# Will this change to a Trainium2 kernel pass its check?

The kernel runs 3 model parts in a row (gpt2xl, stablelm, starcoder3) on the 8 cores of one Trainium2 chip. It is written with Tile and Bass and kept as a source tree under src/, which a build step joins into one file. The check builds it, runs it in the instruction-level simulator with the race detector on, and compares the outputs with a reference. The source before the change passes.

## The change

~~~diff
--- a/src/common/down.py
+++ b/src/common/down.py
@@ -2,7 +2,7 @@
 from src.common.context import BF16, F32
 def new_part(cx, width):
     cx.parts += 1
-    return cx.arena.tile("part", [128, width], BF16, cx.parts % 3)
+    return cx.arena.tile("part", [128, width], BF16, cx.parts % 2)
 def partial_rows(cx, part, hid, kt, weights, width, cut):
     for lo in range(0, width, cut):
         acc = cx.arena.bank("acc", [128, cut], F32)
--- a/src/common/stream.py
+++ b/src/common/stream.py
@@ -5,10 +5,11 @@
     def __init__(self, cx):
         self.cx, self.loads = cx, 0
         self.ring = [cx.tc.alloc_semaphore(f"stream{i}") for i in range(RING)]
-    def load(self, tile, pieces, queues=("sync",), after=None):
+    def load(self, tile, pieces, queues=("sync",), after=None, short=False):
         sem = self.ring[self.loads % RING]
         self.loads += 1
-        pieces = [p for piece in pieces for p in short_runs(*piece)]
+        if short:
+            pieces = [p for piece in pieces for p in short_runs(*piece)]
         with self.cx.tc.tile_critical(name=f"load{self.loads}", done={(sem, 16 * len(pieces)): [tile]}):
             if after is not None:
                 self.cx.nc.sync.keepalive_nop([self.cx.nc.sync.lower_ap(after)])
@@ -39,7 +40,7 @@
             pieces = []
             for index, src in sources:
                 pieces += tiled(t[(slice(None), slice(None), *index)], src[128 * lo : min(rows, 128 * hi)], min(rows, 128 * hi) - 128 * lo)
-            cx.stream.load(t, pieces, after=after)
+            cx.stream.load(t, pieces, after=after, short=True)
             self.tiles.append(t)
             self.parts += [t[:, k] for k in range(hi - lo)]
     def __getitem__(self, k):
--- a/src/gpt2xl/config.py
+++ b/src/gpt2xl/config.py
@@ -5,6 +5,7 @@
 LAST_HEAD = 24 * HEAD
 FF_OWN, FF_LOCAL = 768, 256
 TILES = TOKENS // 128
+STEPS = ((0, 1), (2, 3), (4, 5))
 CHUNKS = {"A": (0, 1), "B": (2, 3, 4, 5)}
 EPS = 1e-5
 KT = ktiles(D)
--- a/src/gpt2xl/ln1.py
+++ b/src/gpt2xl/ln1.py
@@ -1,7 +1,6 @@
 from src.common import evac, mm, norms
 from src.common.context import BF16, F32
-from src.gpt2xl.config import CHUNKS, D, EPS, KT, OWN, PIECES, ROW_CHUNKS, TILES, span
-SECOND = (2, 3, 4, 5, "own")
+from src.gpt2xl.config import D, EPS, KT, OWN, PIECES, ROW_CHUNKS, TILES
 def load(cx, st, tiles, queues=("sync",)):
     x = cx.ins["gpt2xl_x"]
     for j in tiles:
@@ -9,7 +8,7 @@
             t = st.x[j] = cx.arena.tile("xo", [96, D], BF16)
             cx.stream.load(t, [(t[OWN * i : OWN * i + OWN], x[cx.own(128 * i, OWN, OWN), :]) for i in range(TILES)], queues)
         else:
-            t = st.x[j] = cx.arena.tile("x", [128, D], BF16, j % 4)
+            t = st.x[j] = cx.arena.tile("x", [128, D], BF16, j)
             cx.stream.load(t, [(t, x[128 * j : 128 * j + 128, :])], queues)
 def start(cx, st):
     st.hT = cx.arena.tile("hT", [128, 13, 768], BF16)
@@ -23,14 +22,14 @@
         n = st.n[j] = cx.arena.tile("no" if j == "own" else "n", list(st.x[j].shape), BF16, 0 if j == "own" else j % 4)
         norms.normalize(cx, n, st.x[j], stats[i], act=i % 2 == 1)
         yield
-def columns(cx, st, name, ring):
+def columns(cx, st, js, ring):
     gain, bias = (lambda k: cx.vec("g_a", k)), (lambda k: cx.vec("b_a", k))
-    if name == "own":
+    if js == "own":
         yield from norms.rows_to_columns(cx, st.hTo, [(st.n["own"], 0)], PIECES, gain, bias, ring)
     else:
-        first, count = span(name)
-        tiles = [(st.n[j], 128 * j - first) for j in CHUNKS[name]]
-        yield from norms.rows_to_columns(cx, st.hT[:, :, first : first + count], tiles, PIECES, gain, bias, ring)
+        first = 128 * js[0]
+        tiles = [(st.n[j], 128 * j - first) for j in js]
+        yield from norms.rows_to_columns(cx, st.hT[:, :, first : first + 128 * len(js)], tiles, PIECES, gain, bias, ring)
 def residual(cx, st):
     st.xbT = cx.arena.tile("xbT", [128, 13, 96], F32)
     for g in (0, 7):
--- a/src/gpt2xl/mlp_down.py
+++ b/src/gpt2xl/mlp_down.py
@@ -17,7 +17,7 @@
     down.sum_in_columns(cx, y, local, boxes, [cx.consts.stack16] * len(js), KT)
     split_rows(lambda a, b, c: nc.vector.tensor_tensor(a, b, c, ALU.add), st.y0T[:, :, own], y, st.xd[:, :, own])
     yield
-    rows = st.rows[name] = cx.arena.tile("y0r", [n, D], BF16, 0 if name == "A" else 1 + js[0] // 2 % 2)
+    rows = st.rows[name] = cx.arena.tile("y0r" if name == "A" else "y0rB", [n, D], BF16, 0 if name == "A" else js[0] // 2 - 1)
     down.columns_to_rows(cx, rows, st.y0T[:, :, own], KT)
     for i, j in enumerate(js):
         box = st.y0[j]
--- a/src/gpt2xl/plan.py
+++ b/src/gpt2xl/plan.py
@@ -5,7 +5,7 @@
 from src.gpt2xl.config import CHUNKS, D, FF_LOCAL, FF_OWN, LAST_HEAD, QKV, own_span, span
 LN2_PHASES = {"A": ("attn", "attn"), "B": ("ob", "mlpA")}
 REGIONS = [
-    Region("x", 3200, "ln1", "qkv", 4), Region("n", 3200, "ln1", "qkv", 4), Region("xo", 3200, "ln1", "qkv"), Region("no", 3200, "ln1", "qkv"),
+    Region("x", 3200, "ln1", "qkv", 6), Region("n", 3200, "ln1", "qkv", 4), Region("xo", 3200, "ln1", "qkv"), Region("no", 3200, "ln1", "qkv"),
     Region("hT", 19968, "ln1", "qkv"), Region("hTo", 2496, "ln1", "qkv"), Region("xbT", 4992, "ln1", "ob"),
     Region("w3", 14976, "ln1", "qkv"), Region("w2", 3328, "ln1", "qkv"), Region("w24", 4992, "ln1", "qkv"), Region("wo", 41600, "ln1", "ob"),
     Region("wup", 19968, "ln1", "mlpB"), Region("wupL", 6656, "ln1", "mlpA"),
@@ -18,15 +18,15 @@
     Region("mask24", 1536, "qkv", "attn"), Region("keys24", 3072, "ln1", "qkv"), Region("tok24", 4, "ln1", "qkv"),
     Region("mixT", 2496, "ln1", "ob"), Region("h2o", 2496, "attn", "mlpA"),
     Region("hidA", 3072, "mlpA", "mlpA"), Region("hidB", 6144, "mlpB", "l3c"), Region("hidL", 384, "attn", "l3c"),
-    Region("part", 4096, "mlpA", "l3c", 3), Region("xd", 4992, "attn", "l3c"),
-    Region("y0T", 2496, "mlpA", "l3c"), Region("y0r", 3200, "mlpA", "l3c", 3),
+    Region("part", 4096, "mlpA", "l3c", 2), Region("xd", 4992, "attn", "l3c"),
+    Region("y0T", 2496, "mlpA", "l3c"), Region("y0r", 3200, "mlpA", "l3c"), Region("y0rB", 3200, "l3b", "l3c", 2),
     Region("bv", 384, "ln1", "qkv"), Region("bkv", 256, "ln1", "qkv"),
     *(Region("ln2" + c + s, n * own_span(c)[1] * 13, *LN2_PHASES[c]) for c in CHUNKS for s, n in (("_x", 4), ("_t", 4), ("_sq", 2))),
     *(Region("ln2" + c + s, 4 * own_span(c)[1], *LN2_PHASES[c]) for c in CHUNKS for s in ("_mean", "_rstd", "_bits")),
 ]
 BOXES = {"kv24": ([96, 8, 128], "ln1", "attn"), "mix": ([128, 8, QKV], "ln1", "ob"), "h2A": ([128, 8, 13, 32], "ln1", "mlpA")}
 MIDDLE_BOXES = {"h2B": ([128, 8, 13, 64], "ob", "mlpB"), **{f"part{j}": ([128, D], "ob", "mlpA") for j in (0, 1)},
-                **{f"y0_{j}": ([128, D], "ob", "l3c") for j in (0, 1)}}
+                "y0_0": ([128, D], "ob", "l3a"), "y0_1": ([128, D], "ob", "l2n")}
 LATE_BOXES = {f"part{j}": ([128, D], "l3a", "l3c") for j in range(2, 6)}
 PUSHES, MIDDLE_PUSHES, LATE_PUSHES = 1 + 6 + 1, 1 + 2 + 2, 8
 def early_vectors(cx):
--- a/src/gpt2xl/qkv.py
+++ b/src/gpt2xl/qkv.py
@@ -1,6 +1,6 @@
 from src.common import evac, mm
 from src.common.context import ALU, BF16, F32
-from src.gpt2xl.config import CHUNKS, KP, QKV, span
+from src.gpt2xl.config import KP, QKV
 def start(cx, st):
     nc = cx.nc
     st.q01, st.q2, *st.k = (cx.arena.tile("qk", [128, 768], BF16, i) for i in range(5))
@@ -15,8 +15,8 @@
     yield
 def scaled(cx, out, in_, bias):
     cx.nc.vector.tensor_scalar(out, in_, bias, 0.125, ALU.add, ALU.mult)
-def chunk(cx, st, name):
-    first, count = span(name)
+def chunk(cx, st, js):
+    first, count = 128 * js[0], 128 * len(js)
     cols, w, v = slice(first, first + count), st.w3, cx.vec
     lhs = {"q01": lambda k: w[k][:, 0, 0:128], "k01": lambda k: w[k][:, 1, 0:128], "q2": lambda k: st.w2[:, k, :]}
     for m, at in lhs.items():
@@ -31,7 +31,7 @@
             scaled(cx, st.q2[0:64, cols], acc[0:64], v("q2")[0:64])
             evac.shift(cx, st.k[2][0:64, cols], acc[64:128], v("q2")[64:128], act=True)
         yield
-    for j in CHUNKS[name]:
+    for j in js:
         acc = cx.arena.bank("acc", [128, QKV], F32)
         mm.accumulate(cx, acc, [(st.hT[:, k, 128 * j : 128 * j + 128], w[k][:, 2, :]) for k, _ in KP])
         cx.nc.vector.tensor_tensor(st.v[:, j, :], acc, st.bv, ALU.add)
--- a/src/schedule.py
+++ b/src/schedule.py
@@ -7,11 +7,11 @@
 from src.common.stream import Stream
 from src.common.weave import by_hand, chain, run as run_stages, weave
 from src.gpt2xl import attention, head24, ln1, ln2, mlp_down, mlp_up, oproj, plan, qkv
-from src.gpt2xl.config import D
+from src.gpt2xl.config import D, STEPS
 from src.stablelm import down as down2, gate_up, norm as norm2, output as output2, plan as plan2
 from src.stablelm.config import D as D2
 from src.starcoder3 import cache, mix, norm as norm3, oproj as oproj3, plan as plan3, qkv as qkv3, scores
-PHASES = ["ln1", "qkv", "attn", "ob", "mlpA", "mlpB", "l2a", "l2b", "l3a", "l3b", "l3c"]
+PHASES = ["ln1", "qkv", "attn", "ob", "mlpA", "mlpB", "l2n", "l2a", "l2b", "l3a", "l3b", "l3c"]
 RINGS = {"acc": [(0, 1), (1, 1)], "tr": [(2, 1)], "mix": [(3, 1)], "wide": [(4, 2), (6, 2)], "half": [(4, 1), (6, 1)],
          "quad": [(4, 1), (5, 1), (6, 1), (7, 1)], "triple": [(4, 3)], "pair": [(0, 2)]}
 BOXES2 = plan2.BOXES | plan3.EARLY_BOXES
@@ -32,13 +32,18 @@
         layers(cx)
 def layers(cx):
     nc = cx.nc
-    st, st2, st3 = SimpleNamespace(x={}, x2={}, hid={}, sums={}, mix={}, rows={}), SimpleNamespace(wgu=[]), SimpleNamespace()
+    st, st2, st3 = SimpleNamespace(x={}, x2={}, hid={}, sums={}, mix={}, rows={}), SimpleNamespace(wgu=[], parts=[]), SimpleNamespace()
     ln1.load(cx, st, (0, 1))
     cx.consts, cx.vec = Consts(cx), Vectors()
     vectors = [cx.vec.load(cx, "vec0", plan.early_vectors(cx), "scalar")]
     plan.small_loads(cx, st)
     plan.qkv_loads(cx, st)
-    ln1.load(cx, st, (2, 3))
+    ln1.load(cx, st, (2, 3, 4, 5))
+    ln1.load(cx, st, ("own",), ("scalar",))
+    vectors += [cx.vec.load(cx, f"vec{i + 1}", v(cx), "scalar") for i, v in enumerate((plan.late_vectors, plan2.vectors, plan3.vectors))]
+    plan.last_head_loads(cx, st)
+    plan.o_loads(cx, st)
+    plan.up_loads(cx, st)
     ln1.start(cx, st)
     cx.ex = Exchange(cx)
     cx.ex.open(tiles(cx, plan.BOXES), plan.PUSHES)
@@ -46,25 +51,7 @@
     oproj.start(cx, st)
     head24.start(cx, st)
     with by_hand(cx):
-        run_stages(ln1.statistics(cx, st, (0, 1), 0))
-        cx.vec.turn(cx, vectors[0])
-        ln1.load(cx, st, (4, 5, "own"))
-        plan.last_head_loads(cx, st)
-        vectors += [cx.vec.load(cx, f"vec{i + 1}", v(cx), "sync") for i, v in enumerate((plan.late_vectors, plan2.vectors, plan3.vectors))]
-        plan.o_loads(cx, st)
-        plan.up_loads(cx, st)
-        run_stages(ln1.columns(cx, st, "A", "quad"), qkv.third_head(cx, st))
-        second = ln1.statistics(cx, st, ln1.SECOND, 2)
-        weave(qkv.chunk(cx, st, "A"), second)
-        weave(chain(ln1.columns(cx, st, "B", "acc"), ln1.columns(cx, st, "own", "acc")), attention.tiles(cx, st, (0, 1)))
-        weave(qkv.chunk(cx, st, "B"), chain(head24.project(cx, st), ln1.residual(cx, st)))
-        for v in vectors[1:]:
-            cx.vec.turn(cx, v)
-        plan.down_loads(cx, st)
-        ln2.start(cx, st)
-        mlp_up.start(cx, st)
-        weave(attention.tiles(cx, st, (2, 3, 4, 5)), chain(head24.attend(cx, st), oproj.chunk(cx, st, "A"), ln2.chunk(cx, st, "A")))
-        run_stages(mlp_up.local(cx, st, "A"))
+        first_half(cx, st, st2, st3, vectors)
         gathered = nc.dram_tensor("y0_gathered", [4, 128, D], BF16)
         gathered1 = nc.dram_tensor("y1_gathered", [2, 128, D2], BF16)
         cx.ex.open(tiles(cx, plan.MIDDLE_BOXES), plan.MIDDLE_PUSHES)
@@ -77,22 +64,45 @@
         weave(mlp_up.chunk(cx, st, "B"), mlp_down.finish(cx, st, "A", (0, 1)))
         plan2.gate_up_loads(cx, st2, (2, 3), after=st.y0[1])
         plan2.down_loads(cx, st2)
-        plan3.qkv_loads(cx, st3)
+        plan3.query_loads(cx, st3)
         cx.ex.open(tiles(cx, BOXES2), plan2.PUSHES + plan3.EARLY_PUSHES)
         run_stages(norm2.run(cx, st2, st.y0), gate_up.run(cx, st2))
-        plan3.value_loads(cx, st3)
+        plan3.key_loads(cx, st3)
         qkv3.rotation(cx, st3)
         cache.start(cx, st3)
         run_stages(down2.run(cx, st2, ("spec16", "spec8")))
-        run_stages(cache.run(cx, st3))
+        plan3.value_loads(cx, st3, after=cx.ex.boxes["spec8"])
         plan3.o_loads(cx, st3)
         cx.ex.open(tiles(cx, BOXES3) | {"y0_rest": gathered[:], "y1_gathered": gathered1[:]}, plan.LATE_PUSHES + plan2.LATE_PUSHES + plan3.PUSHES)
-        weave(chain(norm3.run(cx, st3, st.y0[0]), qkv3.run(cx, st3)), mlp_down.tile(cx, st, "B", 2))
-        weave(chain(norm3.residual(cx, st3), scores.queries(cx, st3), scores.new_keys(cx, st3), scores.run(cx, st3)), mlp_down.tile(cx, st, "B", 3))
-        weave(mix.run(cx, st3), chain(mlp_down.finish(cx, st, "B", (2, 3)), mlp_down.tile(cx, st, "B", 4)))
-        weave(chain(mix.columns(cx, st3), oproj3.run(cx, st3)), chain(mlp_down.tile(cx, st, "B", 5), output2.run(cx, st2, st.rows["A"])))
-        run_stages(mlp_down.finish(cx, st, "B", (4, 5)))
+        third_layer(cx, st, st2, st3)
     cx.ex.close()
+def first_half(cx, st, st2, st3, vectors):
+    a, b, c = STEPS
+    run_stages(ln1.statistics(cx, st, a, 0))
+    cx.vec.turn(cx, vectors[0])
+    run_stages(ln1.columns(cx, st, a, "quad"), qkv.third_head(cx, st))
+    weave(qkv.chunk(cx, st, a), ln1.statistics(cx, st, b, 2))
+    run_stages(ln1.columns(cx, st, b, "acc"))
+    weave(qkv.chunk(cx, st, b), (attention.tiles(cx, st, a), 2), ln1.statistics(cx, st, c, 4))
+    run_stages(ln1.columns(cx, st, c, "acc"))
+    weave(qkv.chunk(cx, st, c), (attention.tiles(cx, st, b), 2), ln1.statistics(cx, st, ("own",), 6))
+    plan.down_loads(cx, st)
+    plan3.key_value_loads(cx, st3)
+    for v in vectors[1:]:
+        cx.vec.turn(cx, v)
+    ln2.start(cx, st)
+    mlp_up.start(cx, st)
+    head = chain(ln1.columns(cx, st, "own", "acc"), head24.project(cx, st), ln1.residual(cx, st), head24.attend(cx, st))
+    weave(attention.tiles(cx, st, c), (chain(head, oproj.chunk(cx, st, "A"), ln2.chunk(cx, st, "A")), 2))
+    run_stages(mlp_up.local(cx, st, "A"))
+def third_layer(cx, st, st2, st3):
+    weave(norm3.run(cx, st3, st.y0[0]), cache.run(cx, st3))
+    weave(qkv3.run(cx, st3), mlp_down.tile(cx, st, "B", 2))
+    weave(chain(norm3.residual(cx, st3), scores.queries(cx, st3), scores.new_keys(cx, st3), scores.run(cx, st3)),
+          chain(output2.run(cx, st2, st.rows["A"]), mlp_down.tile(cx, st, "B", 3)))
+    weave(mix.run(cx, st3), chain(mlp_down.finish(cx, st, "B", (2, 3)), mlp_down.tile(cx, st, "B", 4)))
+    weave(chain(mix.columns(cx, st3), oproj3.run(cx, st3)), mlp_down.tile(cx, st, "B", 5))
+    run_stages(mlp_down.finish(cx, st, "B", (4, 5)))
 def tiles(cx, boxes):
     return {n: cx.arena.tile("box_" + n, s, BF16) for n, (s, _, _) in boxes.items()}
 def shape_bytes(shape):
--- a/src/stablelm/config.py
+++ b/src/stablelm/config.py
@@ -11,4 +11,6 @@
     if m < 12:
         return [(128 * m, 128, 0)]
     return [(1536, 64, 0), (0, 64, 64)] if m == 12 else [(128 * m - Y0, 128, 0)]
+GATE, TAIL, UP = 0, FF_OWN, FF_OWN + 64
+WIDTH = UP + FF_OWN
 
--- a/src/stablelm/gate_up.py
+++ b/src/stablelm/gate_up.py
@@ -1,17 +1,19 @@
 from src.common import mm
 from src.common.context import ACT, ALU, BF16, F32
-from src.stablelm.config import FF_OWN, TOKENS
+from src.stablelm.config import FF_OWN, GATE, TAIL, TOKENS, UP
 def run(cx, st):
     nc = cx.nc
     st.hid = cx.arena.tile("hid2", [128, 6, 256], BF16)
     nc.gpsimd.memset(st.hid[:, :, TOKENS:], 0.0)
+    for t in st.parts:
+        nc.vector.tensor_copy(t[:, :, TAIL : TAIL + 64], t[:, :, UP + FF_OWN - 64 :])
     project = lambda out, col: mm.accumulate(cx, out, [(st.wgu[k][:, col : col + 128], st.hT[:, k, :]) for k in range(16)])
     for m in range(6):
         both = m < 5
         acc = cx.arena.bank("acc", [128, 2, TOKENS], F32)
-        project(acc[:, 0], 128 * m)
+        project(acc[:, 0], GATE + 128 * m)
         if both:
-            project(acc[:, 1], FF_OWN + 64 + 128 * m)
+            project(acc[:, 1], UP + 128 * m)
         rows = slice(0, 128 if both else 64)
         up = acc[:, 1] if both else acc[64:128, 0]
         act = cx.arena.tile("silu", [128, TOKENS], F32, m % 2)
--- a/src/stablelm/plan.py
+++ b/src/stablelm/plan.py
@@ -1,33 +1,31 @@
 from src.common.arena import Region
 from src.common.context import BF16
 from src.common.stream import Weights, tiled
-from src.stablelm.config import D, FF_OWN, Y0
+from src.stablelm.config import D, FF_OWN, GATE, UP, WIDTH, Y0
 EIGHT = ("core_a", "core_b", "hbm")
 SHARDS = {"stablelm_w_gate": (None, EIGHT), "stablelm_w_up": (None, EIGHT), "stablelm_w_down": (EIGHT, None)}
 REGIONS = [
-    Region("wgu", 16 * 1408 * 2, "mlpA", "l2a"), Region("wdn2", 6 * D * 2, "mlpA", "l2b"),
-    Region("n2", 3200, "l2a", "l2a", 2), Region("h2T", 16 * 192 * 2, "l2a", "l2a"),
+    Region("wgu", 16 * WIDTH * 2, "mlpA", "l2a"), Region("wdn2", 6 * D * 2, "mlpA", "l2b"),
+    Region("n2", 3200, "l2n", "l2n", 2), Region("h2T", 16 * 192 * 2, "l2n", "l2a"),
     Region("silu", 768, "l2a", "l2a", 2), Region("hid2", 6 * 256 * 2, "l2a", "l2b"),
-    Region("y1T", 1024, "l3c", "l3c"), Region("y1r", 4096, "l3c", "l3c"),
+    Region("y1T", 1024, "l3b", "l3c"), Region("y1r", 4096, "l3b", "l3c"),
 ]
-BOXES = {"d2_0": ([128, D], "l2a", "l3c"), "d2_1": ([128, D], "l2a", "l3c")}
+BOXES = {"d2_0": ([128, D], "l2n", "l3c"), "d2_1": ([128, D], "l2n", "l3c")}
 PUSHES, LATE_PUSHES = 2, 2
 def vectors(cx):
     return [(n + "2", [(0, 0, v[:Y0]), (25, 0, v[Y0 + 384 :]), (26, 0, v[Y0 : Y0 + 384])]) for n in "gb" for v in [cx.ins[f"stablelm_{n}_m"]]]
 def gate_up_loads(cx, st, parts, after=None):
-    ins, half, row_bytes = cx.ins, FF_OWN, 2 * 2 * FF_OWN
-    columns = [("w_gate", 0, half, 0), ("w_up", half - 64, half, half), ("w_up", 0, half - 64, half + 64)]
     for lo, hi in ((4 * p, 4 * p + 4) for p in parts):
-        t = cx.arena.tile("wgu", [128, hi - lo, 2 * half], BF16, at=lo * row_bytes)
+        t = cx.arena.tile("wgu", [128, hi - lo, WIDTH], BF16, at=lo * WIDTH * 2)
         pieces = []
-        for name, a, b, at in columns:
-            w, out = ins["stablelm_" + name], slice(at, at + b - a)
+        for name, at in (("w_gate", GATE), ("w_up", UP)):
+            w, out = cx.ins["stablelm_" + name], slice(at, at + FF_OWN)
             if lo < 12:
-                pieces += tiled(t[:, :, out], w[128 * lo : 128 * hi, a:b], 128 * (hi - lo))
+                pieces += tiled(t[:, :, out], w[128 * lo : 128 * hi], 128 * (hi - lo))
             else:
-                pieces += [(t[0:64, 0, out], w[1536:Y0, a:b]), (t[64:128, 0, out], w[Y0 + 384 :, a:b])]
-                pieces += tiled(t[:, 1:4, out], w[Y0 : Y0 + 384, a:b], 384)
-        cx.stream.load(t, pieces, after=after)
+                pieces += [(t[0:64, 0, out], w[1536:Y0]), (t[64:128, 0, out], w[Y0 + 384 :])] + tiled(t[:, 1:4, out], w[Y0 : Y0 + 384], 384)
+        cx.stream.load(t, pieces, after=after, short=True)
+        st.parts.append(t)
         st.wgu += [t[:, k] for k in range(hi - lo)]
 def down_loads(cx, st):
     st.wdn = Weights(cx, "wdn2", [D], [((), cx.ins["stablelm_w_down"][:, :])], FF_OWN, (3,), pad=False)
--- a/src/starcoder3/cache.py
+++ b/src/starcoder3/cache.py
@@ -1,13 +1,11 @@
 from src.common import evac, mm
 from src.common.context import BF16
-from src.starcoder3.plan import cache_pieces
-from src.starcoder3.config import BLOCKS, HEAD, KEYS, PAIRS, PAST
+from src.starcoder3.config import BLOCKS, KEYS, PAIRS, PAST
 def start(cx, st):
     st.kT = cx.arena.tile("kT3", [128, PAIRS, KEYS], BF16)
 def run(cx, st):
     for i in range(PAIRS):
-        k = cx.arena.tile("kn", [128, BLOCKS, HEAD], BF16, i % 2)
-        cx.stream.load(k, cache_pieces(k, cx.ins["starcoder3_k_past"], i))
+        k = st.kn[i]
         turned = cx.arena.bank("wide", [128, BLOCKS, 128], BF16)
         for b in range(BLOCKS):
             mm.transpose(cx, turned[:, b, :], k[:, b, :])
--- a/src/starcoder3/plan.py
+++ b/src/starcoder3/plan.py
@@ -7,9 +7,9 @@
     "w_q": (None, EIGHT), "b_q": (EIGHT,), "w_k": (None, EIGHT), "b_k": (EIGHT,), "w_v": (None, EIGHT), "b_v": (EIGHT,),
     "k_past": (EIGHT, None, None, None), "v_past": (EIGHT, None, None, None), "w_o": (None, EIGHT), "b_o": (EIGHT,)}.items()}
 REGIONS = [
-    Region("wq3", 24 * OWN_COLS * 2, "l2a", "l3a"), Region("wkv3", 24 * 64 * 2, "l2a", "l3a"), Region("wo3", 24 * OWN_COLS * 2, "l3a", "l3c"),
-    Region("kn", BLOCKS * 128 * 2, "l2b", "l2b", 2), Region("kT3", PAIRS * KEYS * 2, "l2b", "l3b"), Region("v3", BLOCKS * 128 * 2, "l2b", "l3c", PAIRS),
-    Region("rot", 256, "l2b", "l3b"), Region("sgn", 4, "l2b", "l2b"), Region("bo3", OWN_COLS * 2, "l2b", "l3b"),
+    Region("wq3", 24 * OWN_COLS * 2, "l2a", "l3a"), Region("wkv3", 24 * 64 * 2, "attn", "l3a"), Region("wo3", 24 * OWN_COLS * 2, "l3a", "l3c"),
+    Region("kn", BLOCKS * 128 * 2, "l2b", "l3a", 6), Region("kT3", PAIRS * KEYS * 2, "l2b", "l3b"), Region("v3", BLOCKS * 128 * 2, "l2b", "l3c", PAIRS),
+    Region("rot", 256, "l2b", "l3b"), Region("sgn", 4, "l2b", "l3a"), Region("bo3", OWN_COLS * 2, "l2b", "l3b"),
     Region("x3T", 768, "l3a", "l3b"), Region("h3T", 1152, "l3a", "l3a"), Region("x3r", D * 2, "l3b", "l3b"), Region("x3o", OWN_COLS * 4, "l3b", "l3c"),
     *(Region("ln3" + n, size, "l3a", "l3a") for n, size in (("_c", 1536), ("_sq", 768), ("_t", 1536), ("_mean", 96), ("_rstd", 96), ("_bits", 96))),
     Region("q3T", 3 * TOKENS * 2, "l3a", "l3a"), Region("kv3T", TOKENS * 2, "l3a", "l3a"), Region("q3r", 448 * 2, "l3a", "l3b"),
@@ -17,7 +17,7 @@
     Region("p3", KEYS * 2, "l3b", "l3c", 2), Region("pt3", BLOCKS * 128 * 2, "l3c", "l3c", 2), Region("ptl", 256, "l3c", "l3c", 2),
     Region("mix3", 144, "l3c", "l3c"), Region("mix3r", OWN_COLS * 2, "l3c", "l3c"), Region("m3T", 24 * TOKENS * 2, "l3c", "l3c"), Region("y2o", OWN_COLS * 2, "l3c", "l3c"),
 ]
-EARLY_BOXES = {"spec16": ([128, Y1], "l2a", "l3a"), "spec8": ([64, Y1], "l2a", "l3a")}
+EARLY_BOXES = {"spec16": ([128, Y1], "l2n", "l3a"), "spec8": ([64, Y1], "l2n", "l3a")}
 BOXES = {"q3": ([24, OWN_COLS], "l3a", "l3b"), "kv3": ([1, 3, 2, 8, 32], "l3a", "l3c"), "m3": ([24, 8, OWN_COLS], "l3a", "l3c"),
          "y2": ([24, 8, OWN_COLS], "l3a", "l3c")}
 EARLY_PUSHES, PUSHES = 2, 2 + 1 + 1
@@ -25,17 +25,22 @@
     v = {k[11:]: a for k, a in cx.ins.items() if k.startswith("starcoder3_")}
     return [("g3", [(0, 0, v["g_a"])]), ("b3", [(0, 0, v["b_a"])]), ("bq3", [(0, 0, v["b_q"])]), ("bkv3", [(0, 0, v["b_k"]), (0, 32, v["b_v"])]),
             *((n, [(0, 0, v[n][0]), (1, 0, v[n][0])]) for n in ("cos", "sin"))]
-def qkv_loads(cx, st):
+def query_loads(cx, st):
+    st.wq = Weights(cx, "wq3", [OWN_COLS], [((), cx.ins["starcoder3_w_q"][:, :])], D, (12,))
+def key_value_loads(cx, st):
     ins = cx.ins
-    st.wq = Weights(cx, "wq3", [OWN_COLS], [((), ins["starcoder3_w_q"][:, :])], D, (12,))
     st.wkv = Weights(cx, "wkv3", [2, 32], [((i,), ins["starcoder3_" + n][:, :]) for i, n in enumerate(("w_k", "w_v"))], D)
 def cache_pieces(dst, cache, i):
     src = cache[i // 2, i % 2].rearrange("(p b) e -> p b e", b=BLOCKS)
     return [(dst[:, a:b], src[:, a:b]) for a, b in ((0, 4), (4, 8), (8, 11))]
-def value_loads(cx, st):
+def key_loads(cx, st):
+    st.kn = [cx.arena.tile("kn", [128, BLOCKS, HEAD], BF16, i) for i in range(PAIRS)]
+    for i, k in enumerate(st.kn):
+        cx.stream.load(k, cache_pieces(k, cx.ins["starcoder3_k_past"], i))
+def value_loads(cx, st, after):
     st.v = [cx.arena.tile("v3", [128, BLOCKS, HEAD], BF16, i) for i in range(PAIRS)]
     for i in range(PAIRS):
-        cx.stream.load(st.v[i], cache_pieces(st.v[i], cx.ins["starcoder3_v_past"], i))
+        cx.stream.load(st.v[i], cache_pieces(st.v[i], cx.ins["starcoder3_v_past"], i), after=after if i == 0 else None)
     st.bo = cx.arena.tile("bo3", [TOKENS, OWN_COLS], BF16)
     cx.stream.load(st.bo, [(st.bo, cx.ins["starcoder3_b_o"][:].partition_broadcast(TOKENS))])
 def o_loads(cx, st):
~~~

## Review

The diff moves many Region lifetimes in src/gpt2xl/plan.py, src/stablelm/plan.py and src/starcoder3/plan.py and inserts the phase l2n. Where are Region and the arena defined, and which lines use tile, bank, at= and after=?

~~~text
$ grep -rnE 'Region\(|arena\.|PHASES|class |def tile|at=|after=' src/common
src/common/down.py:5:    return cx.arena.tile("part", [128, width], BF16, cx.parts % 3)
src/common/down.py:8:        acc = cx.arena.bank("acc", [128, cut], F32)
src/common/down.py:22:    turned = cx.arena.bank("wide", [n, out.shape[1]], BF16)
src/common/arena.py:6:class Region:
src/common/arena.py:40:class Arena:
src/common/arena.py:47:    def tile(self, name, shape, dtype, slot=0, at=0):
src/common/stream.py:4:class Stream:
src/common/stream.py:8:    def load(self, tile, pieces, queues=("sync",), after=None):
src/common/stream.py:24:def tiled(dst, src, n):
src/common/stream.py:28:class Weights:
src/common/stream.py:29:    def __init__(self, cx, region, shape, sources, rows, cuts=(), pad=True, after=None):
src/common/stream.py:36:            t = cx.arena.tile(region, [128, hi - lo, *shape], BF16, at=lo * size)
src/common/stream.py:42:            cx.stream.load(t, pieces, after=after)
src/common/consts.py:4:class Consts:
src/common/consts.py:7:        self.ones = arena.tile("ones", [128, 128], BF16)
src/common/consts.py:9:        self.ident = arena.tile("ident", [128, 128], BF16)
src/common/consts.py:11:        zeros = arena.tile("causal", [128, 128], BF16)
src/common/consts.py:18:        out = cx.arena.tile(name, [8 * a, a], BF16)
src/common/consts.py:22:class Vectors:
src/common/consts.py:26:        rows = cx.arena.tile(region + "_rows", [128, 64], BF16)
src/common/consts.py:46:        turned = cx.arena.bank("tr", [128, n // 2], F32)
src/common/consts.py:49:        table = cx.arena.tile(region, [128, n // 2], F32)
src/common/exchange.py:2:class Exchange:
src/common/context.py:5:class Context:
src/common/norms.py:5:    bits = cx.arena.tile(region, shape, I32, slot)
src/common/norms.py:16:    mv = cx.arena.tile("ln_mv", [p, n, 2], F32, slot)
src/common/norms.py:21:        stats = cx.arena.tile("ln_stats", [rows, len(chunks), 6], F32, slot + i)
src/common/norms.py:26:    var = cx.arena.tile("ln_var", [p, n], F32, slot)
src/common/norms.py:28:    rstd = cx.arena.tile("ln_rstd", [p, n], F32, slot)
src/common/norms.py:35:        low = cx.arena.tile("ln_low", [x.shape[0], 1], F32, cx.lows % 7)
src/common/norms.py:48:        turned = cx.arena.bank(ring, [128, len(ks), tokens], BF16)
src/common/norms.py:66:        parts = [arena.tile(names + "_t", [128, kx, n], BF16, at=at) for at in (0, 2 * kx * n)]
src/common/norms.py:70:    total = arena.bank("acc", [128, n], F32)
src/common/norms.py:72:    mean = arena.tile(names + "_mean", [128, n], F32)
src/common/norms.py:76:    square = arena.tile(names + "_sq", [128, kx, n], BF16)
src/common/norms.py:79:    var = arena.bank("acc", [128, n], F32)
src/common/norms.py:82:    rstd = arena.tile(names + "_rstd", [128, n], F32)
src/common/norms.py:92:        scaled = arena.tile(names + "_t", shape, F32)
~~~

The grep shows Region at src/common/arena.py line 6, Arena at line 40 and tile at line 47, while Weights in src/common/stream.py line 36 passes at=. How are regions placed, and which overlaps does the arena hand to the scheduler when a new tile is taken?

~~~text
$ cat -n src/common/arena.py | sed -n '1,75p'
1	import random
2	from dataclasses import dataclass
3	PARTITION_BYTES = 212_480
4	BANK_BYTES = 2048
5	@dataclass(frozen=True)
6	class Region:
7	    name: str
8	    bytes: int
9	    first: str
10	    last: str
11	    slots: int = 1
12	    @property
13	    def span(self):
14	        return -(-self.bytes // 32) * 32 * self.slots
15	def place(regions, live, rank):
16	    placed, offsets, top = [], {}, 0
17	    for r in sorted(regions, key=rank):
18	        a, b = live[r.name]
19	        at = 0
20	        for lo, hi, first, last in placed:
21	            if first <= b and a <= last and lo < at + r.span:
22	                at = max(at, hi)
23	        offsets[r.name] = at
24	        top = max(top, at + r.span)
25	        placed.append((at, at + r.span, a, b))
26	        placed.sort()
27	    return offsets, top
28	def fit(regions, phases, tries=400):
29	    live = {r.name: (phases.index(r.first), phases.index(r.last)) for r in regions}
30	    best = None
31	    for seed in range(tries):
32	        shake = random.Random(seed)
33	        weight = {r.name: r.span * (1 + (seed > 0) * shake.uniform(-0.6, 0.6)) for r in regions}
34	        offsets, top = place(regions, live, lambda r: (-weight[r.name], r.name))
35	        if best is None or top < best[1]:
36	            best = offsets, top
37	        if top <= PARTITION_BYTES:
38	            return best
39	    raise AssertionError(f"SBUF plan needs {best[1]} bytes per partition")
40	class Arena:
41	    def __init__(self, tc, stack, regions, phases, rings):
42	        self.regions = {r.name: r for r in regions}
43	        self.offsets, self.top = fit(regions, phases)
44	        self.sbuf = stack.enter_context(tc.sbuf_pool(name="arena", bufs=1))
45	        self.psum = stack.enter_context(tc.psum_pool(name="banks", bufs=1))
46	        self.rings, self.turn, self.made = rings, dict.fromkeys(rings, 0), 0
47	    def tile(self, name, shape, dtype, slot=0, at=0):
48	        r = self.regions[name]
49	        size = dtype_bytes(dtype)
50	        for n in shape[1:]:
51	            size *= n
52	        assert at + size <= r.bytes and slot < r.slots, (name, shape, at + size, r.bytes)
53	        self.made += 1
54	        where = self.offsets[name] + slot * (r.span // r.slots) + at
55	        return self.sbuf.tile(list(shape), dtype, offset=where, name=f"{name}_{self.made}", tag=f"{name}_{self.made}")
56	    def bank(self, ring, shape, dtype):
57	        runs = self.rings[ring]
58	        first, count = runs[self.turn[ring] % len(runs)]
59	        self.turn[ring] += 1
60	        size = dtype_bytes(dtype)
61	        for n in shape[1:]:
62	            size *= n
63	        assert size <= count * BANK_BYTES, (ring, shape)
64	        self.made += 1
65	        return self.psum.tile(list(shape), dtype, offset=first * BANK_BYTES, name=f"{ring}_{self.made}", tag=f"{ring}_{self.made}")
66	def dtype_bytes(dtype):
67	    return 4 if "32" in str(dtype) else 2
~~~

src/common/arena.py lines 15 to 27 let regions share bytes when their phase ranges are disjoint, and line 52 asserts slot below the region's slots. Nothing in Arena itself orders tiles; that is left to the pool, still unread. Statistics in the diff now start at slots 0, 2, 4 and 6. What does src/schedule.py set for the shared regions, and in what program order do the old phases run?

~~~text
$ cat -n src/schedule.py | sed -n '1,80p'
1	from contextlib import ExitStack
2	from types import SimpleNamespace
3	from src.common.arena import Arena, Region
4	from src.common.consts import Consts, Vectors
5	from src.common.context import BF16, Context
6	from src.common.exchange import Exchange
7	from src.common.stream import Stream
8	from src.common.weave import by_hand, chain, run as run_stages, weave
9	from src.gpt2xl import attention, head24, ln1, ln2, mlp_down, mlp_up, oproj, plan, qkv
10	from src.gpt2xl.config import D
11	from src.stablelm import down as down2, gate_up, norm as norm2, output as output2, plan as plan2
12	from src.stablelm.config import D as D2
13	from src.starcoder3 import cache, mix, norm as norm3, oproj as oproj3, plan as plan3, qkv as qkv3, scores
14	PHASES = ["ln1", "qkv", "attn", "ob", "mlpA", "mlpB", "l2a", "l2b", "l3a", "l3b", "l3c"]
15	RINGS = {"acc": [(0, 1), (1, 1)], "tr": [(2, 1)], "mix": [(3, 1)], "wide": [(4, 2), (6, 2)], "half": [(4, 1), (6, 1)],
16	         "quad": [(4, 1), (5, 1), (6, 1), (7, 1)], "triple": [(4, 3)], "pair": [(0, 2)]}
17	BOXES2 = plan2.BOXES | plan3.EARLY_BOXES
18	BOXES3 = plan.LATE_BOXES | plan3.BOXES
19	ALL_BOXES = plan.BOXES | plan.MIDDLE_BOXES | BOXES2 | BOXES3
20	COMMON = [
21	    Region("ones", 256, "ln1", "l3c"), Region("ident", 256, "ln1", "l3c"), Region("causal", 256, "ln1", "attn"),
22	    Region("stack16", 32, "ln1", "l3c"), Region("stack8", 32, "ln1", "l3c"), *(Region(f"vec{i}", 256, "ln1", "l3c") for i in range(4)), *(Region(f"vec{i}_rows", 128, "ln1", "qkv") for i in range(4)),
23	    Region("ln_stats", 120, "ln1", "l2a", 7), *(Region("ln_" + n, 64, "ln1", "l2a", 7) for n in ("mv", "rstd", "bits", "var", "low")),
24	]
25	def run(tc, ins, outs):
26	    cx = Context(tc, ins, outs)
27	    cx.core, cx.parts, cx.lows = tc.nc.partition_id(), 0, 0
28	    with ExitStack() as stack:
29	        boxes = [Region("box_" + n, shape_bytes(s), a, b) for n, (s, a, b) in ALL_BOXES.items()]
30	        cx.arena = Arena(tc, stack, COMMON + plan.REGIONS + plan2.REGIONS + plan3.REGIONS + boxes, PHASES, RINGS)
31	        cx.stream = Stream(cx)
32	        layers(cx)
33	def layers(cx):
34	    nc = cx.nc
35	    st, st2, st3 = SimpleNamespace(x={}, x2={}, hid={}, sums={}, mix={}, rows={}), SimpleNamespace(wgu=[]), SimpleNamespace()
36	    ln1.load(cx, st, (0, 1))
37	    cx.consts, cx.vec = Consts(cx), Vectors()
38	    vectors = [cx.vec.load(cx, "vec0", plan.early_vectors(cx), "scalar")]
39	    plan.small_loads(cx, st)
40	    plan.qkv_loads(cx, st)
41	    ln1.load(cx, st, (2, 3))
42	    ln1.start(cx, st)
43	    cx.ex = Exchange(cx)
44	    cx.ex.open(tiles(cx, plan.BOXES), plan.PUSHES)
45	    qkv.start(cx, st)
46	    oproj.start(cx, st)
47	    head24.start(cx, st)
48	    with by_hand(cx):
49	        run_stages(ln1.statistics(cx, st, (0, 1), 0))
50	        cx.vec.turn(cx, vectors[0])
51	        ln1.load(cx, st, (4, 5, "own"))
52	        plan.last_head_loads(cx, st)
53	        vectors += [cx.vec.load(cx, f"vec{i + 1}", v(cx), "sync") for i, v in enumerate((plan.late_vectors, plan2.vectors, plan3.vectors))]
54	        plan.o_loads(cx, st)
55	        plan.up_loads(cx, st)
56	        run_stages(ln1.columns(cx, st, "A", "quad"), qkv.third_head(cx, st))
57	        second = ln1.statistics(cx, st, ln1.SECOND, 2)
58	        weave(qkv.chunk(cx, st, "A"), second)
59	        weave(chain(ln1.columns(cx, st, "B", "acc"), ln1.columns(cx, st, "own", "acc")), attention.tiles(cx, st, (0, 1)))
60	        weave(qkv.chunk(cx, st, "B"), chain(head24.project(cx, st), ln1.residual(cx, st)))
61	        for v in vectors[1:]:
62	            cx.vec.turn(cx, v)
63	        plan.down_loads(cx, st)
64	        ln2.start(cx, st)
65	        mlp_up.start(cx, st)
66	        weave(attention.tiles(cx, st, (2, 3, 4, 5)), chain(head24.attend(cx, st), oproj.chunk(cx, st, "A"), ln2.chunk(cx, st, "A")))
67	        run_stages(mlp_up.local(cx, st, "A"))
68	        gathered = nc.dram_tensor("y0_gathered", [4, 128, D], BF16)
69	        gathered1 = nc.dram_tensor("y1_gathered", [2, 128, D2], BF16)
70	        cx.ex.open(tiles(cx, plan.MIDDLE_BOXES), plan.MIDDLE_PUSHES)
71	        st.y0 = {j: cx.ex.boxes[f"y0_{j}"] if j < 2 else gathered[j - 2] for j in range(6)}
72	        run_stages(oproj.chunk(cx, st, "B"))
73	        plan2.gate_up_loads(cx, st2, (0, 1))
74	        weave(mlp_up.chunk(cx, st, "A"), (ln2.chunk(cx, st, "B"), 2))
75	        st.y0T = cx.arena.tile("y0T", [128, 13, 96], BF16)
76	        run_stages(mlp_down.tile(cx, st, "A", 0), mlp_down.tile(cx, st, "A", 1), mlp_up.local(cx, st, "B"))
77	        weave(mlp_up.chunk(cx, st, "B"), mlp_down.finish(cx, st, "A", (0, 1)))
78	        plan2.gate_up_loads(cx, st2, (2, 3), after=st.y0[1])
79	        plan2.down_loads(cx, st2)
80	        plan3.qkv_loads(cx, st3)
~~~

src/common/arena.py lines 15 to 27 share bytes between disjoint phases, and the diff gives norm2 the new phase l2n for n2 and h2T. Which tiles does src/stablelm/norm.py take, and from which boxes does it read?

~~~text
$ cat -n src/stablelm/norm.py | sed -n '1,40p'
1	from src.common import norms
2	from src.common.context import BF16
3	from src.stablelm.config import EPS, PIECES, REPEATS, ROW_CHUNKS, TOKENS, Y0
4	def run(cx, st, y0):
5	    tiles = []
6	    x = [y0[0], y0[1][:64]]
7	    stats = yield from norms.row_stats(cx, x, ROW_CHUNKS, EPS, 0)
8	    for j, s in enumerate(stats):
9	        n = cx.arena.tile("n2", [x[j].shape[0], Y0], BF16, j)
10	        norms.normalize(cx, n, x[j], s, act=j == 1)
11	        tiles.append((n, 128 * j))
12	    yield
13	    st.hT = cx.arena.tile("h2T", [128, 16, TOKENS], BF16)
14	    yield from norms.rows_to_columns(cx, st.hT, tiles, PIECES, lambda k: cx.vec("g2", k), lambda k: cx.vec("b2", k), "quad", REPEATS)
~~~

src/schedule.py ends at line 80 of what was printed; src/stablelm/norm.py lines 6 to 13 read y0[1] and take n2 and h2T. The diff takes wq3 (first phase l2a) before that run, while n2 and y0_1 end at l2n, so these may share bytes. Head24.project and ln1.residual also move behind loads whose regions begin at attn. What spans and lives do the gpt2xl regions have?

~~~text
$ cat -n src/gpt2xl/plan.py | sed -n '1,80p'
1	import numpy as np
2	from src.common.arena import Region
3	from src.common.context import BF16, F32
4	from src.common.stream import Weights
5	from src.gpt2xl.config import CHUNKS, D, FF_LOCAL, FF_OWN, LAST_HEAD, QKV, own_span, span
6	LN2_PHASES = {"A": ("attn", "attn"), "B": ("ob", "mlpA")}
7	REGIONS = [
8	    Region("x", 3200, "ln1", "qkv", 4), Region("n", 3200, "ln1", "qkv", 4), Region("xo", 3200, "ln1", "qkv"), Region("no", 3200, "ln1", "qkv"),
9	    Region("hT", 19968, "ln1", "qkv"), Region("hTo", 2496, "ln1", "qkv"), Region("xbT", 4992, "ln1", "ob"),
10	    Region("w3", 14976, "ln1", "qkv"), Region("w2", 3328, "ln1", "qkv"), Region("w24", 4992, "ln1", "qkv"), Region("wo", 41600, "ln1", "ob"),
11	    Region("wup", 19968, "ln1", "mlpB"), Region("wupL", 6656, "ln1", "mlpA"),
12	    Region("wdn", 19200, "attn", "l3c"), Region("wdnL", 6400, "attn", "l3c"),
13	    Region("qk", 1536, "ln1", "attn", 5), Region("v", 2304, "ln1", "attn"),
14	    Region("p", 1536, "qkv", "attn", 3), Region("pt", 1536, "qkv", "attn", 3), Region("mixr", 384, "qkv", "attn", 2),
15	    Region("small", 32, "ln1", "l3c", 9),
16	    Region("p24", 1536, "attn", "attn"), Region("pt24", 1536, "attn", "attn"),
17	    Region("kvr", 256, "qkv", "attn"), Region("q24", 192, "ln1", "attn"), Region("k24", 1536, "ln1", "attn"),
18	    Region("mask24", 1536, "qkv", "attn"), Region("keys24", 3072, "ln1", "qkv"), Region("tok24", 4, "ln1", "qkv"),
19	    Region("mixT", 2496, "ln1", "ob"), Region("h2o", 2496, "attn", "mlpA"),
20	    Region("hidA", 3072, "mlpA", "mlpA"), Region("hidB", 6144, "mlpB", "l3c"), Region("hidL", 384, "attn", "l3c"),
21	    Region("part", 4096, "mlpA", "l3c", 3), Region("xd", 4992, "attn", "l3c"),
22	    Region("y0T", 2496, "mlpA", "l3c"), Region("y0r", 3200, "mlpA", "l3c", 3),
23	    Region("bv", 384, "ln1", "qkv"), Region("bkv", 256, "ln1", "qkv"),
24	    *(Region("ln2" + c + s, n * own_span(c)[1] * 13, *LN2_PHASES[c]) for c in CHUNKS for s, n in (("_x", 4), ("_t", 4), ("_sq", 2))),
25	    *(Region("ln2" + c + s, 4 * own_span(c)[1], *LN2_PHASES[c]) for c in CHUNKS for s in ("_mean", "_rstd", "_bits")),
26	]
27	BOXES = {"kv24": ([96, 8, 128], "ln1", "attn"), "mix": ([128, 8, QKV], "ln1", "ob"), "h2A": ([128, 8, 13, 32], "ln1", "mlpA")}
28	MIDDLE_BOXES = {"h2B": ([128, 8, 13, 64], "ob", "mlpB"), **{f"part{j}": ([128, D], "ob", "mlpA") for j in (0, 1)},
29	                **{f"y0_{j}": ([128, D], "ob", "l3c") for j in (0, 1)}}
30	LATE_BOXES = {f"part{j}": ([128, D], "l3a", "l3c") for j in range(2, 6)}
31	PUSHES, MIDDLE_PUSHES, LATE_PUSHES = 1 + 6 + 1, 1 + 2 + 2, 8
32	def early_vectors(cx):
33	    v = {k[7:]: a for k, a in cx.ins.items() if k.startswith("gpt2xl_")}
34	    q, k = v["b_q"], v["b_k"]
35	    return [("g_a", [(0, 0, v["g_a"])]), ("b_a", [(0, 0, v["b_a"])]), ("q01", [(0, 0, q[cx.own(0, QKV, 128)])]), ("k01", [(0, 0, k[cx.own(0, QKV, 128)])]),
36	            ("q2", [(0, 0, q[cx.own(128, QKV, 64)]), (1, 0, k[cx.own(128, QKV, 64)])]), ("q24", [(0, 0, q[LAST_HEAD:])]), ("b_o", [(0, 0, v["b_o"])])]
37	def late_vectors(cx):
38	    v = {k[7:]: a for k, a in cx.ins.items() if k.startswith("gpt2xl_")}
39	    return [*((n, [(0, 0, v[n])]) for n in ("g_m", "b_m", "b_down")), ("b_up", [(0, 0, v["b_up"][cx.own(0, FF_OWN, FF_OWN)])]),
40	            ("b_upL", [(0, 0, v["b_up"][8 * FF_OWN :])])]
41	def small_loads(cx, st):
42	    ins, load = cx.ins, cx.stream.load
43	    st.bv = cx.arena.tile("bv", [128, QKV], BF16)
44	    load(st.bv, [(st.bv, ins["gpt2xl_b_v"][cx.own(0, QKV, QKV)].partition_broadcast(128))], ("scalar",))
45	    st.bkv = cx.arena.tile("bkv", [96, 2, 64], BF16)
46	    load(st.bkv, [(st.bkv[:, i], ins["gpt2xl_" + n][LAST_HEAD:].partition_broadcast(96)) for i, n in enumerate(("b_k", "b_v"))], ("scalar",))
47	    numbers = np.array([[128 * j + 16 * c + a for j in range(6) for a in range(16)] for c in range(8)], np.float32)
48	    table = cx.nc.inline_tensor(numbers, "own_tokens")
49	    st.tok24 = cx.arena.tile("tok24", [96, 1], F32)
50	    load(st.tok24, [(st.tok24, table[cx.own(0, 1, 1), :].rearrange("o p -> p o"))], ("scalar",))
51	def qkv_loads(cx, st):
52	    names, ins = ("w_q", "w_k", "w_v"), cx.ins
53	    st.w3 = Weights(cx, "w3", [3, QKV], [((i,), ins["gpt2xl_" + n][:, cx.own(0, QKV, QKV)]) for i, n in enumerate(names)], D, (6,))
54	def last_head_loads(cx, st):
55	    names, ins = ("w_q", "w_k", "w_v"), cx.ins
56	    st.w24 = Weights(cx, "w24", [3, 64], [((i,), ins["gpt2xl_" + n][:, LAST_HEAD:]) for i, n in enumerate(names)], D)
57	def o_loads(cx, st):
58	    st.wo = Weights(cx, "wo", [D], [((), cx.ins["gpt2xl_w_o"])], D, (3, 6, 9))
59	def up_loads(cx, st):
60	    up = cx.ins["gpt2xl_w_up"]
61	    st.wup = Weights(cx, "wup", [FF_OWN], [((), up[:, cx.own(0, FF_OWN, FF_OWN)])], D, (6,))
62	    st.wupL = Weights(cx, "wupL", [FF_LOCAL], [((), up[:, 8 * FF_OWN :])], D)
63	def down_loads(cx, st):
64	    down = cx.ins["gpt2xl_w_down"]
65	    st.wdn = Weights(cx, "wdn", [D], [((), down[cx.own(0, FF_OWN, FF_OWN), :])], FF_OWN, (3,))
66	    st.wdnL = Weights(cx, "wdnL", [D], [((), down[8 * FF_OWN :, :])], FF_LOCAL)
~~~

Some sizes in src/starcoder3/plan.py and src/stablelm/plan.py use names. What values do the constants D, OWN_COLS, BLOCKS, PAIRS, KEYS, TOKENS, Y1 and HEAD have?

~~~text
$ grep -rnE '^[A-Z0-9_, ]+ = [^\[]|def (shape_bytes|own_span|span|ktiles)|Region\(|^    return|^BOXES|_BOXES' src
src/main.py:5:    return {**stablelm_plan.SHARDS, **starcoder3_plan.SHARDS}
src/starcoder3/config.py:1:TOKENS, D, OWN_COLS, Y1 = 24, 3072, 384, 2048
src/starcoder3/config.py:2:SEQS, PAST, HEAD, GROUP = 3, 1408, 128, 12
src/starcoder3/config.py:3:KEYS = PAST + 1
src/starcoder3/config.py:4:BLOCKS = PAST // 128
src/starcoder3/config.py:5:PAIRS = 2 * SEQS
src/starcoder3/config.py:6:EPS, SCALE = 1e-5, 0.088388348
src/starcoder3/config.py:8:ROUNDS = ((0, 1, 2, 3), (4, 5))
src/starcoder3/plan.py:5:EIGHT = ("core_a", "core_b", "hbm")
src/starcoder3/plan.py:6:SHARDS = {"starcoder3_" + n: s for n, s in {
src/starcoder3/plan.py:10:    Region("wq3", 24 * OWN_COLS * 2, "l2a", "l3a"), Region("wkv3", 24 * 64 * 2, "l2a", "l3a"), Region("wo3", 24 * OWN_COLS * 2, "l3a", "l3c"),
src/starcoder3/plan.py:11:    Region("kn", BLOCKS * 128 * 2, "l2b", "l2b", 2), Region("kT3", PAIRS * KEYS * 2, "l2b", "l3b"), Region("v3", BLOCKS * 128 * 2, "l2b", "l3c", PAIRS),
src/starcoder3/plan.py:12:    Region("rot", 256, "l2b", "l3b"), Region("sgn", 4, "l2b", "l2b"), Region("bo3", OWN_COLS * 2, "l2b", "l3b"),
src/starcoder3/plan.py:13:    Region("x3T", 768, "l3a", "l3b"), Region("h3T", 1152, "l3a", "l3a"), Region("x3r", D * 2, "l3b", "l3b"), Region("x3o", OWN_COLS * 4, "l3b", "l3c"),
src/starcoder3/plan.py:14:    *(Region("ln3" + n, size, "l3a", "l3a") for n, size in (("_c", 1536), ("_sq", 768), ("_t", 1536), ("_mean", 96), ("_rstd", 96), ("_bits", 96))),
src/starcoder3/plan.py:15:    Region("q3T", 3 * TOKENS * 2, "l3a", "l3a"), Region("kv3T", TOKENS * 2, "l3a", "l3a"), Region("q3r", 448 * 2, "l3a", "l3b"),
src/starcoder3/plan.py:16:    Region("qp", PAIRS * 32 * 2, "l3b", "l3b"), Region("kn3", PAIRS * 2, "l3b", "l3b"),
src/starcoder3/plan.py:17:    Region("p3", KEYS * 2, "l3b", "l3c", 2), Region("pt3", BLOCKS * 128 * 2, "l3c", "l3c", 2), Region("ptl", 256, "l3c", "l3c", 2),
src/starcoder3/plan.py:18:    Region("mix3", 144, "l3c", "l3c"), Region("mix3r", OWN_COLS * 2, "l3c", "l3c"), Region("m3T", 24 * TOKENS * 2, "l3c", "l3c"), Region("y2o", OWN_COLS * 2, "l3c", "l3c"),
src/starcoder3/plan.py:20:EARLY_BOXES = {"spec16": ([128, Y1], "l2a", "l3a"), "spec8": ([64, Y1], "l2a", "l3a")}
src/starcoder3/plan.py:21:BOXES = {"q3": ([24, OWN_COLS], "l3a", "l3b"), "kv3": ([1, 3, 2, 8, 32], "l3a", "l3c"), "m3": ([24, 8, OWN_COLS], "l3a", "l3c"),
src/starcoder3/plan.py:23:EARLY_PUSHES, PUSHES = 2, 2 + 1 + 1
src/starcoder3/plan.py:26:    return [("g3", [(0, 0, v["g_a"])]), ("b3", [(0, 0, v["b_a"])]), ("bq3", [(0, 0, v["b_q"])]), ("bkv3", [(0, 0, v["b_k"]), (0, 32, v["b_v"])]),
src/starcoder3/plan.py:34:    return [(dst[:, a:b], src[:, a:b]) for a, b in ((0, 4), (4, 8), (8, 11))]
src/schedule.py:15:RINGS = {"acc": [(0, 1), (1, 1)], "tr": [(2, 1)], "mix": [(3, 1)], "wide": [(4, 2), (6, 2)], "half": [(4, 1), (6, 1)],
src/schedule.py:17:BOXES2 = plan2.BOXES | plan3.EARLY_BOXES
src/schedule.py:18:BOXES3 = plan.LATE_BOXES | plan3.BOXES
src/schedule.py:19:ALL_BOXES = plan.BOXES | plan.MIDDLE_BOXES | BOXES2 | BOXES3
src/schedule.py:21:    Region("ones", 256, "ln1", "l3c"), Region("ident", 256, "ln1", "l3c"), Region("causal", 256, "ln1", "attn"),
src/schedule.py:22:    Region("stack16", 32, "ln1", "l3c"), Region("stack8", 32, "ln1", "l3c"), *(Region(f"vec{i}", 256, "ln1", "l3c") for i in range(4)), *(Region(f"vec{i}_rows", 128, "ln1", "qkv") for i in range(4)),
src/schedule.py:23:    Region("ln_stats", 120, "ln1", "l2a", 7), *(Region("ln_" + n, 64, "ln1", "l2a", 7) for n in ("mv", "rstd", "bits", "var", "low")),
src/schedule.py:29:        boxes = [Region("box_" + n, shape_bytes(s), a, b) for n, (s, a, b) in ALL_BOXES.items()]
src/schedule.py:70:        cx.ex.open(tiles(cx, plan.MIDDLE_BOXES), plan.MIDDLE_PUSHES)
src/schedule.py:97:    return {n: cx.arena.tile("box_" + n, s, BF16) for n, (s, _, _) in boxes.items()}
src/schedule.py:98:def shape_bytes(shape):
src/schedule.py:102:    return size
src/common/down.py:5:    return cx.arena.tile("part", [128, width], BF16, cx.parts % 3)
src/common/arena.py:3:PARTITION_BYTES = 212_480
src/common/arena.py:4:BANK_BYTES = 2048
src/common/arena.py:13:    def span(self):
(122 lines in all)
~~~

src/common/arena.py line 55 hands a fixed offset to sbuf.tile. Which library files and lines describe offset=, overlapping tiles and their release?

~~~text
$ grep -rnE 'overlap.*(tile|offset|pool|slot|release)|(tile|release|offset).*overlap' docs
(library or docs, not printed)
~~~

The docs grep pointed to docs/trainium-docs/programming-models/02-tile.md line 48 on hand-placed tiles; src/gpt2xl/plan.py line 29 shows y0_1 lived to l3c before the change. What happens when an older overlapping tile, such as one sharing bytes with wq3, is still read by code that comes after the newer tile's first write?

~~~text
$ cat -n docs/trainium-docs/programming-models/02-tile.md | sed -n '44,72p'
(library or docs, not printed)
~~~

Which sources load or create the qkv-ended tiles and the attn-first ones, and where are hTo, no, xo, w24, keys24, tok24, bkv and y0[1] used, to see who still reads after a later tile is taken?

~~~text
$ grep -rnE 'hTo|w24|keys24|"no"|tok24|bkv|st\.x\[|y0\[|st\.y0\b|arena\.tile\("(ln2|q24|p24|pt24|mask24|kvr|xd|h2o|hidL)' src
src/starcoder3/norm.py:8:    residual = lambda m: [(y0[0:48, col : col + n], c.ident[0:48, 1:48:2], slice(base, base + n)) for col, n, base in y0_columns(m)]
src/starcoder3/norm.py:21:        mm.transpose(cx, turned[:, col : col + n], st.x[:, m, :])
src/starcoder3/plan.py:26:    return [("g3", [(0, 0, v["g_a"])]), ("b3", [(0, 0, v["b_a"])]), ("bq3", [(0, 0, v["b_q"])]), ("bkv3", [(0, 0, v["b_k"]), (0, 32, v["b_v"])]),
src/starcoder3/qkv.py:22:    evac.shift(cx, kvT, acc[0:64, 3], cx.vec("bkv3")[0:64])
src/schedule.py:71:        st.y0 = {j: cx.ex.boxes[f"y0_{j}"] if j < 2 else gathered[j - 2] for j in range(6)}
src/schedule.py:78:        plan2.gate_up_loads(cx, st2, (2, 3), after=st.y0[1])
src/schedule.py:82:        run_stages(norm2.run(cx, st2, st.y0), gate_up.run(cx, st2))
src/schedule.py:90:        weave(chain(norm3.run(cx, st3, st.y0[0]), qkv3.run(cx, st3)), mlp_down.tile(cx, st, "B", 2))
src/gpt2xl/ln2.py:5:    st.xd = cx.arena.tile("xd", [128, 13, 96], F32)
src/gpt2xl/ln2.py:6:    st.h2o = cx.arena.tile("h2o", [128, 13 * 96], BF16)
src/gpt2xl/head24.py:7:    st.q24 = cx.arena.tile("q24", [128, 96], BF16)
src/gpt2xl/head24.py:11:    st.keys24 = cx.arena.tile("keys24", [96, 768], F32)
src/gpt2xl/head24.py:12:    cx.nc.gpsimd.iota(st.keys24, [[16, 8], [128, 6], [1, 16]], base=0, channel_multiplier=0, allow_small_or_imprecise_dtypes=True)
src/gpt2xl/head24.py:14:    w = st.w24
src/gpt2xl/head24.py:16:    mm.accumulate(cx, acc, [(st.hTo[:, k, :], w[k][:, 1:3, :]) for k, _ in KP])
src/gpt2xl/head24.py:17:    rows = cx.arena.tile("kvr", [96, 2, 64], BF16)
src/gpt2xl/head24.py:18:    cx.nc.vector.tensor_tensor(rows, acc, st.bkv, ALU.add)
src/gpt2xl/head24.py:21:    mm.accumulate(cx, acc, [(w[k][:, 0, :], st.hTo[:, k, :]) for k, _ in KP])
src/gpt2xl/head24.py:23:    st.mask24 = cx.arena.tile("mask24", [96, 768], BF16)
src/gpt2xl/head24.py:24:    cx.nc.vector.tensor_scalar(st.mask24, st.keys24, st.tok24, MASKED, ALU.is_gt, ALU.mult)
src/gpt2xl/head24.py:38:    p = cx.arena.tile("p24", [96, 768], BF16)
src/gpt2xl/head24.py:44:    pt = cx.arena.tile("pt24", [96, 8, 96], BF16)
src/gpt2xl/plan.py:8:    Region("x", 3200, "ln1", "qkv", 4), Region("n", 3200, "ln1", "qkv", 4), Region("xo", 3200, "ln1", "qkv"), Region("no", 3200, "ln1", "qkv"),
src/gpt2xl/plan.py:9:    Region("hT", 19968, "ln1", "qkv"), Region("hTo", 2496, "ln1", "qkv"), Region("xbT", 4992, "ln1", "ob"),
src/gpt2xl/plan.py:10:    Region("w3", 14976, "ln1", "qkv"), Region("w2", 3328, "ln1", "qkv"), Region("w24", 4992, "ln1", "qkv"), Region("wo", 41600, "ln1", "ob"),
src/gpt2xl/plan.py:18:    Region("mask24", 1536, "qkv", "attn"), Region("keys24", 3072, "ln1", "qkv"), Region("tok24", 4, "ln1", "qkv"),
src/gpt2xl/plan.py:23:    Region("bv", 384, "ln1", "qkv"), Region("bkv", 256, "ln1", "qkv"),
src/gpt2xl/plan.py:45:    st.bkv = cx.arena.tile("bkv", [96, 2, 64], BF16)
src/gpt2xl/plan.py:46:    load(st.bkv, [(st.bkv[:, i], ins["gpt2xl_" + n][LAST_HEAD:].partition_broadcast(96)) for i, n in enumerate(("b_k", "b_v"))], ("scalar",))
src/gpt2xl/plan.py:49:    st.tok24 = cx.arena.tile("tok24", [96, 1], F32)
src/gpt2xl/plan.py:50:    load(st.tok24, [(st.tok24, table[cx.own(0, 1, 1), :].rearrange("o p -> p o"))], ("scalar",))
src/gpt2xl/plan.py:56:    st.w24 = Weights(cx, "w24", [3, 64], [((i,), ins["gpt2xl_" + n][:, LAST_HEAD:]) for i, n in enumerate(names)], D)
src/gpt2xl/mlp_down.py:23:        box = st.y0[j]
src/gpt2xl/mlp_up.py:6:    st.hidL = cx.arena.tile("hidL", [128, 2, 96], BF16)
src/gpt2xl/ln1.py:9:            t = st.x[j] = cx.arena.tile("xo", [96, D], BF16)
src/gpt2xl/ln1.py:12:            t = st.x[j] = cx.arena.tile("x", [128, D], BF16, j % 4)
src/gpt2xl/ln1.py:16:    st.hTo = cx.arena.tile("hTo", [128, 13, 96], BF16)
src/gpt2xl/ln1.py:17:    for t in (st.hT, st.hTo):
src/gpt2xl/ln1.py:21:    stats = yield from norms.row_stats(cx, [st.x[j] for j in tiles], ROW_CHUNKS, EPS, slot)
src/gpt2xl/ln1.py:23:        n = st.n[j] = cx.arena.tile("no" if j == "own" else "n", list(st.x[j].shape), BF16, 0 if j == "own" else j % 4)
(45 lines in all)
~~~

Line 48 of the Tile page says of tiles placed with offset= that the first write to such a tile is held back until every tile written earlier on its bytes has been used for the last time. The grep above showed xd and h2o at src/gpt2xl/ln2.py lines 5 and 6, and hidL at src/gpt2xl/mlp_up.py line 6. Which lines read wq and wkv, which engines memset tiles, and what are stablelm's FF_OWN and D?

~~~text
$ grep -rnE 'st\.wq\b|st\.wkv|memset|def start|FF_OWN,? .*=|^TOKENS|^Y0|^D,|^QKV|^HEAD|D = |"hidL"|def own_span|def normalize|def rows_to_columns' src
src/starcoder3/config.py:1:TOKENS, D, OWN_COLS, Y1 = 24, 3072, 384, 2048
src/starcoder3/plan.py:30:    st.wq = Weights(cx, "wq3", [OWN_COLS], [((), ins["starcoder3_w_q"][:, :])], D, (12,))
src/starcoder3/plan.py:31:    st.wkv = Weights(cx, "wkv3", [2, 32], [((i,), ins["starcoder3_" + n][:, :]) for i, n in enumerate(("w_k", "w_v"))], D)
src/starcoder3/cache.py:5:def start(cx, st):
src/starcoder3/scores.py:9:    cx.nc.gpsimd.memset(st.qp, 0.0)
src/starcoder3/qkv.py:18:        mm.accumulate(cx, acc[:, h], [(st.wq[k][:, HEAD * h : HEAD * h + HEAD], st.h[:, k, :]) for k in range(24)])
src/starcoder3/qkv.py:21:    mm.accumulate(cx, acc[0:64, 3], [(st.wkv[k].rearrange("p i c -> p (i c)"), st.h[:, k, :]) for k in range(24)])
src/common/stream.py:38:                cx.nc.gpsimd.memset(t[rows % 128 :, hi - lo - 1], 0.0)
src/common/weave.py:2:ORDERED = {mybir.EngineType.PE, mybir.EngineType.Activation, mybir.EngineType.DVE}
src/common/consts.py:3:MASKED = -1e30
src/common/consts.py:8:        nc.vector.memset(self.ones, 1.0)
src/common/consts.py:12:        nc.vector.memset(zeros, 0.0)
src/common/consts.py:27:        cx.nc.vector.memset(rows, 0.0)
src/common/norms.py:18:        nc.gpsimd.memset(mv, 1.0)
src/common/norms.py:32:def normalize(cx, out, x, stats, act=False):
src/common/norms.py:41:def rows_to_columns(cx, out, tiles, pieces, gain, bias, ring, reuse=()):
src/build.py:155:LOADED = {}
src/gpt2xl/config.py:2:TOKENS, D, HEAD, FF = 768, 1600, 64, 6400
src/gpt2xl/config.py:3:HEADS_OWN, OWN = 3, 16
src/gpt2xl/config.py:4:QKV = HEADS_OWN * HEAD
src/gpt2xl/config.py:5:LAST_HEAD = 24 * HEAD
src/gpt2xl/config.py:6:FF_OWN, FF_LOCAL = 768, 256
src/gpt2xl/config.py:18:def own_span(chunk):
src/gpt2xl/ln2.py:4:def start(cx, st):
src/gpt2xl/head24.py:6:def start(cx, st):
src/gpt2xl/head24.py:8:    cx.nc.gpsimd.memset(st.q24[64:128], 0.0)
src/gpt2xl/head24.py:10:    cx.nc.gpsimd.memset(st.k24[64:128], 0.0)
src/gpt2xl/plan.py:20:    Region("hidA", 3072, "mlpA", "mlpA"), Region("hidB", 6144, "mlpB", "l3c"), Region("hidL", 384, "attn", "l3c"),
src/gpt2xl/mlp_up.py:5:def start(cx, st):
src/gpt2xl/mlp_up.py:6:    st.hidL = cx.arena.tile("hidL", [128, 2, 96], BF16)
src/gpt2xl/qkv.py:4:def start(cx, st):
src/gpt2xl/qkv.py:8:        nc.gpsimd.memset(t[rows], 0.0)
src/gpt2xl/ln1.py:4:SECOND = (2, 3, 4, 5, "own")
src/gpt2xl/ln1.py:14:def start(cx, st):
src/gpt2xl/ln1.py:18:        cx.nc.gpsimd.memset(t[64:128, 12], 0.0)
src/gpt2xl/oproj.py:4:def start(cx, st):
src/gpt2xl/oproj.py:6:    cx.nc.gpsimd.memset(st.mixT[64:128, 12, :], 0.0)
src/gpt2xl/oproj.py:26:    nc.vector.memset(x[64:128, 12:13, :], 0.0)
src/stablelm/config.py:2:TOKENS, D, FF_OWN, EPS = 192, 2048, 704, 1e-6
src/stablelm/config.py:3:Y0 = 1600
(43 lines in all)
~~~

The same first write rule makes n2's write decisive. Which engine writes n2 in normalize, and which instructions read it afterwards in rows_to_columns of src/common/norms.py, named by src/stablelm/norm.py lines 10 and 14? And do slots 4 and 6 of ln_mv keep below seven?

~~~text
$ cat -n src/common/norms.py | sed -n '12,62p'
12	        nc.vector.tensor_tensor(t, t, v, ALU.mult)
13	        nc.vector.scalar_tensor_tensor(out, t, 1.5, out, ALU.add, ALU.mult)
14	def row_stats(cx, tiles, chunks, eps, slot):
15	    nc, n, p = cx.nc, len(tiles), max(t.shape[0] for t in tiles)
16	    mv = cx.arena.tile("ln_mv", [p, n, 2], F32, slot)
17	    if any(t.shape[0] < p for t in tiles):
18	        nc.gpsimd.memset(mv, 1.0)
19	    for i, x in enumerate(tiles):
20	        rows = x.shape[0]
21	        stats = cx.arena.tile("ln_stats", [rows, len(chunks), 6], F32, slot + i)
22	        for c, (lo, hi) in enumerate(chunks):
23	            nc.vector.bn_stats(stats[:, c, :], x[:, lo:hi])
24	        nc.vector.bn_aggr(mv[:rows, i, :], stats)
25	        yield
26	    var = cx.arena.tile("ln_var", [p, n], F32, slot)
27	    nc.vector.tensor_scalar(var, mv[:, :, 1], eps, None, ALU.add)
28	    rstd = cx.arena.tile("ln_rstd", [p, n], F32, slot)
29	    rsqrt(cx, rstd, var, "ln_bits", slot)
30	    yield
31	    return [(mv[: x.shape[0], i, 0:1], rstd[: x.shape[0], i : i + 1]) for i, x in enumerate(tiles)]
32	def normalize(cx, out, x, stats, act=False):
33	    mean, rstd = stats
34	    if act:
35	        low = cx.arena.tile("ln_low", [x.shape[0], 1], F32, cx.lows % 7)
36	        cx.lows += 1
37	        cx.nc.vector.tensor_scalar(low, mean, rstd, -1.0, ALU.mult, ALU.mult)
38	        cx.nc.scalar.activation(out, x, ACT.Identity, bias=low, scale=rstd)
39	    else:
40	        cx.nc.vector.tensor_scalar(out, x, mean, rstd, ALU.subtract, ALU.mult)
41	def rows_to_columns(cx, out, tiles, pieces, gain, bias, ring, reuse=()):
42	    tokens = sum(t.shape[0] for t, _ in tiles)
43	    group = min(max(1, 1024 // tokens), -(-len(pieces) // 2))
44	    twins = dict(reuse)
45	    plain = [k for k in range(len(pieces)) if k not in twins.values()]
46	    for g in range(0, len(plain), group):
47	        ks = plain[g : g + group]
48	        turned = cx.arena.bank(ring, [128, len(ks), tokens], BF16)
49	        for i, k in enumerate(ks):
50	            for col, n, base in pieces[k]:
51	                for tile, first in tiles:
52	                    mm.transpose(cx, turned[base : base + n, i, first : first + tile.shape[0]], tile[:, col : col + n])
53	        act = evac.pick(cx)
54	        for i, k in enumerate(ks):
55	            high = max(base + n for _, n, base in pieces[k])
56	            for k2 in (k, twins.get(k)):
57	                if k2 is not None:
58	                    r = slice(0, high)
59	                    evac.affine(cx, out[r, k2, :], turned[r, i, :], gain(k2)[r], bias(k2)[r], act)
60	        yield
61	def columns(cx, out, x, c, tiles, width, eps, gain, bias, names):
62	    nc, arena, ones = cx.nc, cx.arena, cx.consts.ones
~~~

FF_OWN 704 and D 2048 give wgu 47104 bytes and wdn2 24576. src/common/norms.py line 40 writes n2[0] on Vector; src/starcoder3/qkv.py line 18 reads wq in matmuls. Slots 4 and 6 stay under seven. What starts mlp_up besides hidL was not opened; the printed lines of the memset grep show ln2.py line 4 and mlp_up.py lines 5 and 6, but no memset in either file. Does the n2 and wq3 overlap close a cycle?

## Verdict

1. The change inserts phase l2n before l2a. n2 becomes l2n to l2n; wq3 stays l2a to l3a. Before, both were live in l2a, so place (src/common/arena.py lines 20 to 22) kept them apart. Now their ranges are disjoint.
2. Placement for the unshaken order (seed 0), largest first: wgu 0 to 47104, wdn2 (24576) to 71680, wup 71680 to 91648, wdn from 91648. wq3 (18432) goes to 71680, since wup ends at mlpB. n2 (6400), live in l2n, also finds 71680 free. Whether seed 0 fits 212480 bytes is likely but close; with another seed the overlap is likely, not shown.
3. Program order contradicts the phases: query_loads takes and writes wq3 before norm2.run takes n2 (src/stablelm/norm.py line 9).
4. The Tile page says of tiles placed with offset= that a first write waits for the last use of tiles written earlier on its bytes. So, if the two share bytes, n2's write (src/common/norms.py lines 38 and 40) waits for wq3's last matmul, src/starcoder3/qkv.py line 18. That stands later and likely needs the second layer's output, which needs n2. This is likely a cycle, which weighs most.
5. Tiles of attn are loaded before head24.project reads qkv tiles: wkv3 and wdn are DMA writes without a padding memset, as 3072 and 768 are multiples of 128. They likely only wait. Exchange order, the part ring of 2 and the semaphore counts were not opened and stay open.

Forecast: deadlock.

## The check

~~~text
tile_stack_gpt2xl_stablelm_starcoder3.py: 37 modules, 1243 lines
E   concourse.bass_interp.DeadlockException: Deadlock detected!
E   Tile kn_351_2677 (needed by I-4006, InstRemoteWaitInc from src/common/stream.py:13) is waiting for a slot of tag 'kn_351' (without tag= or offset=, a tile's tag is its name) of pool 'arena' (bufs=1); live tiles on the bytes of that tag's free slots: wgu_274_1868.
E   Tile kn_352_2678 (needed by I-4011, InstRemoteWaitInc from src/common/stream.py:13) is waiting for a slot of tag 'kn_352' (without tag= or offset=, a tile's tag is its name) of pool 'arena' (bufs=1); live tiles on the bytes of that tag's free slots: wgu_274_1868.
E   Tile kn_353_2679 (needed by I-4016, InstRemoteWaitInc from src/common/stream.py:13) is waiting for a slot of tag 'kn_353' (without tag= or offset=, a tile's tag is its name) of pool 'arena' (bufs=1); live tiles on the bytes of that tag's free slots: wgu_274_1868.
E   Tile kn_354_2680 (needed by I-4021, InstRemoteWaitInc from src/common/stream.py:13) is waiting for a slot of tag 'kn_354' (without tag= or offset=, a tile's tag is its name) of pool 'arena' (bufs=1); live tiles on the bytes of that tag's free slots: wgu_274_1868.
E   Tile kn_355_2681 (needed by I-4026, InstRemoteWaitInc from src/common/stream.py:13) is waiting for a slot of tag 'kn_355' (without tag= or offset=, a tile's tag is its name) of pool 'arena' (bufs=1); live tiles on the bytes of that tag's free slots: wgu_274_1868, wgu_275_1876.
E   Tile kn_356_2682 (needed by I-4031, InstRemoteWaitInc from src/common/stream.py:13) is waiting for a slot of tag 'kn_356' (without tag= or offset=, a tile's tag is its name) of pool 'arena' (bufs=1); live tiles on the bytes of that tag's free slots: wgu_275_1876.
E   Tile v3_370_2801 (needed by I-4036, InstRemoteWaitInc from src/common/stream.py:13) is waiting for a slot of tag 'v3_370' (without tag= or offset=, a tile's tag is its name) of pool 'arena' (bufs=1); live tiles on the bytes of that tag's free slots: box_y0_1_270_1677.
E   Tile v3_371_2802 (needed by I-4041, InstRemoteWaitInc from src/common/stream.py:13) is waiting for a slot of tag 'v3_371' (without tag= or offset=, a tile's tag is its name) of pool 'arena' (bufs=1); live tiles on the bytes of that tag's free slots: box_y0_1_270_1677.
E   Tile wo3_377_2849 (needed by I-4071, InstRemoteWaitInc from src/common/stream.py:13) is waiting for a slot of tag 'wo3_377' (without tag= or offset=, a tile's tag is its name) of pool 'arena' (bufs=1); live tiles on the bytes of that tag's free slots: wgu_275_1876, wgu_315_2317.
E   Tile wo3_378_2854 (needed by I-4076, InstRemoteWaitInc from src/common/stream.py:13) is waiting for a slot of tag 'wo3_378' (without tag= or offset=, a tile's tag is its name) of pool 'arena' (bufs=1); live tiles on the bytes of that tag's free slots: wgu_315_2317.
E   Tile n2_331_2417 (needed by I-2418, InstTensorScalarPtr from src/common/norms.py:40) is waiting for a slot of tag 'n2_331' (without tag= or offset=, a tile's tag is its name) of pool 'arena' (bufs=1); live tiles on the bytes of that tag's free slots: wq3_319_2369.
E   If tiles on the same bytes must be live at the same time, give one of them other bytes, for example with offset= or a larger ring window.
Core 0 deadlocked waiting for tile slot kn_351_2677 (space=SB, bytes=360448, tag=Some("kn_351_arena_102")) in I-4006
Core 0 deadlocked waiting for tile slot kn_352_2678 (space=SB, bytes=360448, tag=Some("kn_352_arena_102")) in I-4011
Core 0 deadlocked waiting for tile slot kn_353_2679 (space=SB, bytes=360448, tag=Some("kn_353_arena_102")) in I-4016
Core 0 deadlocked waiting for tile slot kn_354_2680 (space=SB, bytes=360448, tag=Some("kn_354_arena_102")) in I-4021
Core 0 deadlocked waiting for tile slot kn_355_2681 (space=SB, bytes=360448, tag=Some("kn_355_arena_102")) in I-4026
Core 0 deadlocked waiting for tile slot kn_356_2682 (space=SB, bytes=360448, tag=Some("kn_356_arena_102")) in I-4031
Core 0 deadlocked waiting for tile slot v3_370_2801 (space=SB, bytes=360448, tag=Some("v3_370_arena_102")) in I-4036
Core 0 deadlocked waiting for tile slot v3_371_2802 (space=SB, bytes=360448, tag=Some("v3_371_arena_102")) in I-4041
Core 0 deadlocked waiting for tile slot wo3_377_2849 (space=SB, bytes=1179648, tag=Some("wo3_377_arena_102")) in I-4071
Core 0 deadlocked waiting for tile slot wo3_378_2854 (space=SB, bytes=1179648, tag=Some("wo3_378_arena_102")) in I-4076
Core 0 deadlocked waiting for tile slot n2_331_2417 (space=SB, bytes=409600, tag=Some("n2_331_arena_102")) in I-2418
(cores stuck: [0]; every core's waits and its program are in check.log)
1 failed
~~~

## Finding the cause

The check deadlocked in the build: n2_331 waits for bytes that wq3_319 still holds, so the n2 and wq3 overlap does close a cycle. The kn, v3 and wo3 entries wait for wgu and box_y0_1, which likely follow from the same stop. Does starting wq3 at l2n remove the cycle, and does the plan then still fit?

Tile's scheduler stopped at the build. The message names n2_331, needed by the Vector instruction of src/common/norms.py line 40, waiting for bytes on which wq3_319 is live. query_loads writes wq3 before norm2.run takes n2, and qkv3 reads wq3 long after, so both are live together. The change put n2 into the new phase l2n alone and left wq3 beginning at l2a; before, both were in l2a. place (src/common/arena.py lines 20 to 22) separates only regions with overlapping phase ranges, and the message shows that the two now share bytes. The waits of kn, v3 and wo3 on wgu and box_y0_1 likely follow, since norm2 and gate_up, which read those, cannot proceed.

~~~diff
--- a/src/starcoder3/plan.py
+++ b/src/starcoder3/plan.py
@@ -7,7 +7,7 @@
     "w_q": (None, EIGHT), "b_q": (EIGHT,), "w_k": (None, EIGHT), "b_k": (EIGHT,), "w_v": (None, EIGHT), "b_v": (EIGHT,),
     "k_past": (EIGHT, None, None, None), "v_past": (EIGHT, None, None, None), "w_o": (None, EIGHT), "b_o": (EIGHT,)}.items()}
 REGIONS = [
-    Region("wq3", 24 * OWN_COLS * 2, "l2a", "l3a"), Region("wkv3", 24 * 64 * 2, "attn", "l3a"), Region("wo3", 24 * OWN_COLS * 2, "l3a", "l3c"),
+    Region("wq3", 24 * OWN_COLS * 2, "l2n", "l3a"), Region("wkv3", 24 * 64 * 2, "attn", "l3a"), Region("wo3", 24 * OWN_COLS * 2, "l3a", "l3c"),
     Region("kn", BLOCKS * 128 * 2, "l2b", "l3a", 6), Region("kT3", PAIRS * KEYS * 2, "l2b", "l3b"), Region("v3", BLOCKS * 128 * 2, "l2b", "l3c", PAIRS),
     Region("rot", 256, "l2b", "l3b"), Region("sgn", 4, "l2b", "l3a"), Region("bo3", OWN_COLS * 2, "l2b", "l3b"),
     Region("x3T", 768, "l3a", "l3b"), Region("h3T", 1152, "l3a", "l3a"), Region("x3r", D * 2, "l3b", "l3b"), Region("x3o", OWN_COLS * 4, "l3b", "l3c"),
~~~

With wq3 live from l2n, the arena keeps it off n2 and box_y0_1. The plan should still fit 212480 bytes, the build should find an order, and the check should likely pass. What remains uncertain is the fit and the places that were not opened.

~~~text
tile_stack_gpt2xl_stablelm_starcoder3.py: 37 modules, 1243 lines
Relative error of output 0 in the simulator: 3.837e-03
Relative error of output 1 in the simulator: 5.463e-03
Relative error of output 2 in the simulator: 6.046e-03
1 passed
~~~

## Why

The change gives n2 the phase l2n alone but leaves wq3 beginning at l2a, so place in src/common/arena.py may let them share bytes. Yet query_loads stands before norm2.run, and src/starcoder3/qkv.py line 18 reads wq3 after it, so wq3 is still needed when n2 is written. Tile's scheduler stopped the build with n2_331 waiting for bytes on which wq3_319 is live. With only the first phase of wq3 set to l2n, the check passed. That run does not isolate n2 from other tiles that the new placement may have moved. In these runs, with wq3 taken before n2, the build deadlocked where their phase ranges were disjoint, and the check passed where they shared a phase, l2a before the change and l2n after the patch.

Read before the verdict: src/common/arena.py:1-75, src/schedule.py:1-80, src/stablelm/norm.py:1-40, src/gpt2xl/plan.py:1-80, docs/trainium-docs/programming-models/02-tile.md:44-72, src/common/norms.py:12-62.
